# Will this change to a Trainium2 kernel pass its check?

The kernel runs 3 model parts in a row (t5enc, olmod, granited) on the 8 cores of one Trainium2 chip. It is written with Tile and Bass and kept as a source tree under src/, which a build step joins into one file. The check builds it, runs it in the instruction-level simulator with the race detector on, and compares the outputs with a reference. The source before the change passes.

## The change

~~~diff
--- a/src/common/arena.py
+++ b/src/common/arena.py
@@ -1,6 +1,6 @@
 from concourse import bass
 from src.common.base import BF16, F32, P, bytes_of
-from src.common.memory import ALIGN, BANK, ZONES
+from src.common.memory import ALIGN, BANK, BANKS, ZONES
 class Arena:
     def __init__(self, sbuf, psum):
         self.sbuf, self.psum = sbuf, psum
@@ -17,8 +17,10 @@
         return Zone(self, lo + skip, hi)
     def bank(self, name, shape, dtype, n):
         return self.psum.tile(shape, dtype, name=name, offset=BANK * n)
-    def banks(self, *numbers):
-        return Ring(self.bank, numbers)
+    def banks(self, stage):
+        return Ring(self.bank, BANKS[stage])
+    def fixed(self, stage, columns=BANK // 4):
+        return [self.bank(f"bank{n}", [P, columns], F32, n) for n in BANKS[stage]]
 class Zone:
     def __init__(self, arena, lo, hi):
         self.arena, self.next, self.hi = arena, lo, hi
--- a/src/common/memory.py
+++ b/src/common/memory.py
@@ -11,4 +11,17 @@
     ("h", 3328),
 )
 BANK = 2048
+BANKS = {
+    "t5enc start": (3, 4, 5, 6, 7, 0, 1, 2),
+    "t5enc exps": (0, 1),
+    "t5enc products": (2,),
+    "t5enc attention": (3,),
+    "t5enc scores": (4, 6),
+    "t5enc last attention": (4, 5, 6, 7, 3),
+    "t5enc ffn": (0, 1, 2, 3, 4, 5, 6, 7),
+    "olmod transposes": (5, 6, 7),
+    "olmod": (0, 1, 2, 3, 4),
+    "granited keys": (5, 6, 7, 4),
+    "granited": (0, 1, 2, 3),
+}
 
--- a/src/granited/mlp.py
+++ b/src/granited/mlp.py
@@ -2,8 +2,7 @@
 from src.common.matmul import accumulate, side_by_side
 from src.common.norms import by_steps
 from src.granited.config import B, D, EPS
-from src.granited.residual import sum_squares
-from src.granited.rows import pick_rows, x_tile
+from src.granited.residual import pick_rows, sum_squares, x_tile
 def out_proj(L, l):
     y, wo, mix = L.ps.bank("yo"), L.w[l, "o"], L.got["mix", l]
     for t in range(2):
--- a/src/granited/plan.py
+++ b/src/granited/plan.py
@@ -15,7 +15,7 @@
     landings(L, f, last)
     attention(L, h, f)
     mlp(L, g, f)
-    L.ps, L.pk = L.arena.banks(0, 1, 2, 3), L.arena.banks(5, 6, 7, 4)
+    L.pk, L.ps = L.arena.banks("granited keys"), L.arena.banks("granited")
 def slots(L, a, b, c, d, e):
     ring = lambda *places: Ring(L.arena.tile, places)
     q0 = a.take(2 * SLOT)
--- a/src/granited/qkv.py
+++ b/src/granited/qkv.py
@@ -3,7 +3,7 @@
 from src.common.matmul import accumulate, side_by_side
 from src.common.norms import by_exp
 from src.granited.config import B, D, E, KTW, KV
-from src.granited.rows import pick_rows, x_tile
+from src.granited.residual import pick_rows, x_tile
 def new_keys(L):
     L.kt = L.kt_ring.tile([128, 16, KTW], BF16, "kt")
 def prep_keys(L, l, groups):
--- a/src/granited/residual.py
+++ b/src/granited/residual.py
@@ -1,4 +1,4 @@
-from src.common.base import BF16, F32
+from src.common.base import ALU, BF16, F32
 from src.common.evacuate import plus, times
 from src.common.exchange import ONE_ROW
 from src.common.layout import blocks, every
@@ -6,6 +6,13 @@
 from src.common.norms import row_sums, squares, two_summands
 from src.granited.config import B, LAYERS
 ORDER = [(which, l) for l in range(LAYERS) for which in (1, 0)]
+def x_tile(xa, j):
+    return xa[:, j // 2, B * (j % 2) : B * (j % 2) + B]
+def pick_rows(L, by_column, scale, out):
+    junk = L.junk_ring.tile([128, B], F32, "junk")
+    L.nc.vector.scalar_tensor_tensor(
+        junk[:], by_column, scale, L.stack32[:], op0=ALU.mult, op1=ALU.mult, accum_out=out
+    )
 def gain(table, n):
     which, l = ORDER[n]
     return table[:, which, l if which else l + 1, :]
--- a/src/granited/rows.py
+++ /dev/null
@@ -1,10 +0,0 @@
-from src.common.base import ALU, F32
-from src.granited.config import B
-def x_tile(xa, j):
-    return xa[:, j // 2, B * (j % 2) : B * (j % 2) + B]
-def pick_rows(L, by_column, scale, out):
-    junk = L.junk_ring.tile([128, B], F32, "junk")
-    L.nc.vector.scalar_tensor_tensor(
-        junk[:], by_column, scale, L.stack32[:], op0=ALU.mult, op1=ALU.mult, accum_out=out
-    )
-
--- a/src/olmod/oproj.py
+++ /dev/null
@@ -1,41 +0,0 @@
-from src.common.base import BF16, F32, N_CORES
-from src.common.evacuate import copier, plus, scaled, transposed
-from src.common.layout import every, span
-from src.common.matmul import side_by_side
-from src.olmod.config import B, DC
-from src.olmod.rows import bf16_rows, column_halves, norm_of, rows_out
-HALF = DC // 2
-def output_projection(L):
-    chunks = every(L.a_all[:].rearrange("b r n -> b (r n)"), DC)
-    for half in range(2):
-        here = span(half, 1, HALF)
-        ps = L.tp.tile([128, HALF, B], BF16, "tp")
-        bank = [ps[:, k, :] for k in range(HALF)], ps[:]
-        transposed(L.nc, L.mt_all[:, here, :], chunks[here], L.const.ident[:B, :B], bank, half)
-    _, ps = column_halves(L, "ps_y")
-    side_by_side(
-        L.nc, ps, lambda c, n: (L.mt_all[:, c, :], L.wo[:, c, 128 * n : 128 * (n + 1)]), range(DC)
-    )
-    rows_out(L, ps, 0, L.b_mine)
-    L.ex.gather("b", L.b_all[:], L.b_mine[:])
-def residual_on_pe(L):
-    L.ps_x1 = [L.ps.tile([128, HALF, B], F32, "ps_x1") for _ in range(2)]
-    for c, chunk in enumerate(every(L.xn, DC)):
-        L.nc.tensor.matmul(
-            L.ps_x1[c // 8][:, c % 8, :], chunk, L.const.ident[:B, :B],
-            start=c % 8 == 0, stop=False, skip_group_check=True,
-        )
-def first_residual(L):
-    nc = L.nc
-    chunks = every(L.a_all[:].rearrange("b r n -> b (r n)"), DC)
-    norm_of(L, L.r_a[:], L.b_all, L.ss_a[:])
-    nc.vector.tensor_copy(L.a_all[:], bf16_rows(L.b_all))
-    scaled(nc, L.diag[:], L.const.ident_f[:B, :B], L.r_a[:])
-    for half in range(2):
-        here, ps = span(half, 1, HALF), L.ps_x1[half]
-        for k, chunk in enumerate(chunks[here]):
-            nc.tensor.matmul(ps[:, k, :], chunk, L.diag[:], start=False, stop=True, skip_group_check=True)
-        copier(nc, half)(L.x1t[:, here, :], ps[:])
-def first_residual_rows(L):
-    plus(L.nc, L.x1n[:], bf16_rows(L.b_all), L.r_a[:], L.xn[:].rearrange("b (r n) -> b r n", r=N_CORES))
-
--- a/src/olmod/out.py
+++ /dev/null
@@ -1,10 +0,0 @@
-from src.common.base import N_CORES
-from src.common.evacuate import plus
-from src.common.handover import store_rows
-from src.olmod.rows import bf16_rows, norm_of
-def second_residual(L):
-    norm_of(L, L.ss_m[:], L.d_all, L.ss_m[:])
-    res = L.res[:].rearrange("b (r n) -> b r n", r=N_CORES)
-    plus(L.nc, res, bf16_rows(L.d_all), L.ss_m[:], L.x1n[:])
-    store_rows([L.nc.scalar], L.out, L.res)
-
--- a/src/olmod/plan.py
+++ b/src/olmod/plan.py
@@ -27,7 +27,7 @@
     L.v_new = spare("v_new", [NG, HD])
     masks(L, a.zone("h"))
     late_tiles(L, a.zone("f"))
-    L.tp, L.ps = a.banks(5, 6, 7), a.banks(0, 1, 2, 3, 4)
+    L.tp, L.ps = a.banks("olmod transposes"), a.banks("olmod")
 def early_rows(L, z):
     L.xn = z("xn", [D], parts=B)
     L.row_b, L.row_g = z("row_b", [6, 128], parts=1), z("row_g", [2, NL], parts=1)
--- /dev/null
+++ b/src/olmod/residual.py
@@ -0,0 +1,46 @@
+from src.common.base import BF16, F32, N_CORES
+from src.common.evacuate import copier, plus, scaled, transposed
+from src.common.handover import store_rows
+from src.common.layout import every, span
+from src.common.matmul import side_by_side
+from src.olmod.config import B, DC
+from src.olmod.rows import bf16_rows, column_halves, norm_of, rows_out
+HALF = DC // 2
+def output_projection(L):
+    chunks = every(L.a_all[:].rearrange("b r n -> b (r n)"), DC)
+    for half in range(2):
+        here = span(half, 1, HALF)
+        ps = L.tp.tile([128, HALF, B], BF16, "tp")
+        bank = [ps[:, k, :] for k in range(HALF)], ps[:]
+        transposed(L.nc, L.mt_all[:, here, :], chunks[here], L.const.ident[:B, :B], bank, half)
+    _, ps = column_halves(L, "ps_y")
+    side_by_side(
+        L.nc, ps, lambda c, n: (L.mt_all[:, c, :], L.wo[:, c, 128 * n : 128 * (n + 1)]), range(DC)
+    )
+    rows_out(L, ps, 0, L.b_mine)
+    L.ex.gather("b", L.b_all[:], L.b_mine[:])
+def residual_on_pe(L):
+    L.ps_x1 = [L.ps.tile([128, HALF, B], F32, "ps_x1") for _ in range(2)]
+    for c, chunk in enumerate(every(L.xn, DC)):
+        L.nc.tensor.matmul(
+            L.ps_x1[c // 8][:, c % 8, :], chunk, L.const.ident[:B, :B],
+            start=c % 8 == 0, stop=False, skip_group_check=True,
+        )
+def first_residual(L):
+    nc = L.nc
+    chunks = every(L.a_all[:].rearrange("b r n -> b (r n)"), DC)
+    norm_of(L, L.r_a[:], L.b_all, L.ss_a[:])
+    nc.vector.tensor_copy(L.a_all[:], bf16_rows(L.b_all))
+    scaled(nc, L.diag[:], L.const.ident_f[:B, :B], L.r_a[:])
+    for half in range(2):
+        here, ps = span(half, 1, HALF), L.ps_x1[half]
+        for k, chunk in enumerate(chunks[here]):
+            nc.tensor.matmul(ps[:, k, :], chunk, L.diag[:], start=False, stop=True, skip_group_check=True)
+        copier(nc, half)(L.x1t[:, here, :], ps[:])
+def first_residual_rows(L):
+    plus(L.nc, L.x1n[:], bf16_rows(L.b_all), L.r_a[:], L.xn[:].rearrange("b (r n) -> b r n", r=N_CORES))
+def second_residual(L):
+    norm_of(L, L.ss_m[:], L.d_all, L.ss_m[:])
+    plus(L.nc, L.res[:].rearrange("b (r n) -> b r n", r=N_CORES), bf16_rows(L.d_all), L.ss_m[:], L.x1n[:])
+    store_rows([L.nc.scalar], L.out, L.res)
+
--- a/src/olmod/steps.py
+++ b/src/olmod/steps.py
@@ -1,7 +1,7 @@
 from src.common.base import BF16
 from src.common.constants import LN_EXP, SILU, preload
 from src.common.matmul import idle
-from src.olmod import attn, consts, down, loads, mlp, oproj, out, plan, qkv
+from src.olmod import attn, consts, down, loads, mlp, plan, qkv, residual
 from src.olmod.config import AHEAD, DC, EPS, FH, NG, NT, WARM_A, WARM_B, WARM_K, WARM_X, WARM_Z
 def warm(L, n, behind=None):
     idle(L.nc, L.tp.bank("ps_warm"), L.const.zeros, n, behind)
@@ -33,12 +33,12 @@
     consts.gains(L)
     warm(L, WARM_A)
 def output(L):
-    oproj.output_projection(L)
-    oproj.residual_on_pe(L)
-def residual(L):
+    residual.output_projection(L)
+    residual.residual_on_pe(L)
+def first_residual(L):
     warm(L, WARM_B)
     warm(L, WARM_X, L.b_all[:].bitcast(BF16)[:, 0, :8])
-    oproj.first_residual(L)
+    residual.first_residual(L)
 def hidden(L):
     preload(L.nc, SILU)
     mlp.gate_up(L, 0, range(DC))
@@ -59,7 +59,7 @@
     warm(L, WARM_K)
     qkv.rotate_qk(L)
 def settle(L):
-    oproj.first_residual_rows(L)
+    residual.first_residual_rows(L)
     L.ex.settle(L.ss_mine, L.a_mine, L.b_mine, L.z_mine)
     warm(L, WARM_Z)
 def steps(L):
@@ -79,11 +79,11 @@
         "values": lambda: cached_values(L),
         "mix": lambda: mix(L),
         "output": lambda: output(L),
-        "residual": lambda: residual(L),
+        "residual": lambda: first_residual(L),
         "hidden": lambda: hidden(L),
         "down": lambda: down.finish_down(L),
         "settle": lambda: settle(L),
         "sum": lambda: down.sum_partials(L),
-        "result": lambda: out.second_residual(L),
+        "result": lambda: residual.second_residual(L),
     }
 
--- a/src/schedule.py
+++ b/src/schedule.py
@@ -5,7 +5,7 @@
 from src.granited.config import B as GRANITED_ROWS
 from src.olmod import steps as olmod
 from src.olmod.config import B as OLMOD_ROWS
-from src.t5enc import attn, plan
+from src.t5enc import plan
 from src.t5enc import steps as t5enc
 START = """
     B6 T0 U0 B1 T1 U1 B1 K0 T2 R0 K1 E0 R1 U2 E1 T3 K2 R2 E2 U3 T4 K3 R3 U4 E3 T5 K4 R4 K5 E4 U5
@@ -46,11 +46,11 @@
     run("t5enc", START)
     t5enc.late_constants(t5)
     with ex.block(plan.block(t5)):
-        attn.banks(t5)
+        plan.attention_banks(t5)
         run("t5enc", ATTENTION)
-        t5.ring = arena.banks(4, 5, 6, 7, 3)
+        t5.ring = arena.banks("t5enc last attention")
         run("t5enc", LAST_ATTENTION)
-        t5.ring = arena.banks(*range(8))
+        t5.ring = arena.banks("t5enc ffn")
         run("t5enc", FEED_FORWARD)
     with ex.block(ol.block):
         run("olmod", OLMOD)
--- a/src/t5enc/attn.py
+++ b/src/t5enc/attn.py
@@ -6,12 +6,6 @@
 from src.common.softmax import biased_minus, exps, inverse
 from src.t5enc.config import DH, HEADS, N_PB, N_PT, N_SN, NT, T
 from src.t5enc.plan import PB_O, PT_O, SN_O
-def banks(L):
-    a = L.arena
-    L.pt_bank = [a.bank(f"pt{n}", [P, 512], F32, n) for n in range(2)]
-    L.o_bank = a.bank("o", [P, 512], F32, 2)
-    L.ring = a.banks(3)
-    L.s = [a.bank(f"s{n}", [P, 1024], F32, 4 + 2 * n) for n in range(2)]
 def exp_tile(L, n):
     return cut(L.scratch, PB_O + (n % N_PB) * T * 2, [T])
 def exp_t(L, n):
--- a/src/t5enc/plan.py
+++ b/src/t5enc/plan.py
@@ -60,6 +60,10 @@
     L.ssq2, L.rstd2, L.split2 = z("ssq2", [8 * NT], F32), z("rstd2", [NT], F32), z("split2", [2 * NT])
     L.ssq = [sums(f"ssq_in{n}", [8 * 32 * len(group)]) for n, group in enumerate(SSQ_GROUPS)]
     L.colf, L.rowf = sums("colf", [32], F32), sums("rowf", [32], F32)
+def attention_banks(L):
+    a = L.arena
+    L.pt_bank, (L.o_bank,), L.s = a.fixed("t5enc exps"), a.fixed("t5enc products"), a.fixed("t5enc scores", 1024)
+    L.ring = a.banks("t5enc attention")
 def block(L):
     free = [L.land[:, 0 : XT_O // 2], L.scratch[:, SCRATCH // 2 - 16 :]]
     return Block([*free, *(t[:] for t in (*L.xy, *L.ssq))], 4 * NT + len(SSQ_GROUPS))
--- a/src/t5enc/steps.py
+++ b/src/t5enc/steps.py
@@ -7,7 +7,7 @@
     nc = L.nc
     plan.allocate(L)
     L.ffn_counters = Counters(L.tc, "ffn", "pe", "dve", "act", "mul")
-    L.ring = L.arena.banks(3, 4, 5, 6, 7, 0, 1, 2)
+    L.ring = L.arena.banks("t5enc start")
     loads.first(L)
     L.const.first()
     nc.scalar.activation(out=L.junk[:, 0:1], in_=L.const.zeros[:, 0:1], func=ACTF.Exp)
~~~

## Review

The diff moves bank numbers into a table, drops three modules and merges their functions into two residual.py files. Which lines across src/ still call banks, or import rows, oproj, out, residual or attn.banks, and does any line outside the diff keep the old form?

~~~text
$ grep -rnE 'banks\(|\.bank\(|granited\.rows|oproj|import .*\bout\b|\bout\.|residual|_bank\b|x_tile|pick_rows' src
src/olmod/plan.py:30:    L.tp, L.ps = a.banks(5, 6, 7), a.banks(0, 1, 2, 3, 4)
src/olmod/steps.py:4:from src.olmod import attn, consts, down, loads, mlp, oproj, out, plan, qkv
src/olmod/steps.py:7:    idle(L.nc, L.tp.bank("ps_warm"), L.const.zeros, n, behind)
src/olmod/steps.py:36:    oproj.output_projection(L)
src/olmod/steps.py:37:    oproj.residual_on_pe(L)
src/olmod/steps.py:38:def residual(L):
src/olmod/steps.py:41:    oproj.first_residual(L)
src/olmod/steps.py:62:    oproj.first_residual_rows(L)
src/olmod/steps.py:82:        "residual": lambda: residual(L),
src/olmod/steps.py:87:        "result": lambda: out.second_residual(L),
src/olmod/out.py:5:def second_residual(L):
src/olmod/oproj.py:21:def residual_on_pe(L):
src/olmod/oproj.py:28:def first_residual(L):
src/olmod/oproj.py:39:def first_residual_rows(L):
src/schedule.py:29:    granited.load_early mix granited.constants output granited.rope residual hidden down settle sum
src/schedule.py:49:        attn.banks(t5)
src/schedule.py:51:        t5.ring = arena.banks(4, 5, 6, 7, 3)
src/schedule.py:53:        t5.ring = arena.banks(*range(8))
src/common/handover.py:7:    width = out.shape[1] // len(queues)
src/common/arena.py:20:    def banks(self, *numbers):
src/common/softmax.py:18:    if sums.shape[-1] > 1 and out.shape != sums.shape:
src/build.py:29:            out.add(n.name)
src/build.py:36:                out.add(n.id)
src/build.py:38:                out.add(n.name)
src/build.py:194:        out.append(f"# ---- {name}")
src/granited/mlp.py:5:from src.granited.residual import sum_squares
src/granited/mlp.py:6:from src.granited.rows import pick_rows, x_tile
src/granited/mlp.py:8:    y, wo, mix = L.ps.bank("yo"), L.w[l, "o"], L.got["mix", l]
src/granited/mlp.py:10:        pairs = [(wo[:, j, t::2], x_tile(mix, j)) for j in range(16)]
src/granited/mlp.py:14:    nc, xa, gu = L.nc, L.got["xm", l], L.ps.bank("gu")
src/granited/mlp.py:17:        return x_tile(xa, i), L.w[l, f"gu{i // 2}"][:, :, 0, at : at + 128]
src/granited/mlp.py:20:    pick_rows(L, sum_squares(L, "xm", l), 1.0 / D, L.stm[:, 0:1])
src/granited/mlp.py:31:    y, hid = L.ps.bank("yd"), L.got["hid", l]
src/granited/attn.py:7:    sc = L.ps.bank("sc")
src/granited/attn.py:25:    nc, pt = L.nc, L.ps.bank("pt")
src/granited/attn.py:32:    pn = L.ps.bank("pn")
src/granited/attn.py:43:    nc, vsb, mx = L.nc, L.w[l, "v"], L.ps.bank("mx")
src/granited/rows.py:3:def x_tile(xa, j):
src/granited/rows.py:5:def pick_rows(L, by_column, scale, out):
src/granited/consts.py:23:    ps = L.pk.bank("trig")
(93 lines in all)
~~~

The output shows mixed old call sites that the diff rewrites, but it was cut at 40 of 93 lines, so the complete list is not shown. The hits after granited/consts.py line 23 are still missing: which lines there call banks or touch pt_bank, o_bank, ring or the s tiles?

~~~text
$ grep -rnE 'banks\(|\.bank\(|granited\.rows|pt_bank|o_bank|L\.ring|L\.s\[|L\.s\b|attn\.banks|import .*attn|olmod\.out|olmod\.oproj' src/t5enc
src/t5enc/down.py:7:    bank, hid = L.ring.bank(), hid_view(L, i)
src/t5enc/stats.py:11:    bank = L.ring.bank()
src/t5enc/attn.py:9:def banks(L):
src/t5enc/attn.py:11:    L.pt_bank = [a.bank(f"pt{n}", [P, 512], F32, n) for n in range(2)]
src/t5enc/attn.py:12:    L.o_bank = a.bank("o", [P, 512], F32, 2)
src/t5enc/attn.py:13:    L.ring = a.banks(3)
src/t5enc/attn.py:14:    L.s = [a.bank(f"s{n}", [P, 1024], F32, 4 + 2 * n) for n in range(2)]
src/t5enc/attn.py:25:            L.nc.tensor.matmul(L.s[hh][:, lo:hi], q, k, start=True, stop=True)
src/t5enc/attn.py:33:        biased_minus(L.nc, sn, L.s[hh][:, 0:T], L.bias[h][:, c0 : c0 + T], nmax)
src/t5enc/attn.py:37:    view = L.pt_bank[hh][:].bitcast(BF16)
src/t5enc/attn.py:46:            L.o_bank[:, h * (DH + 1) : (h + 1) * (DH + 1)],
src/t5enc/attn.py:50:    o = L.o_bank[:, 0 : HEADS * (DH + 1)].rearrange("p (h d) -> p h d", h=HEADS)
src/t5enc/attn.py:56:    view = L.ring.bank()[:].bitcast(BF16)[:, 0 : 2 * P]
src/t5enc/steps.py:4:from src.t5enc import attn, down, ffn, loads, plan, qkv, stats, wo
src/t5enc/steps.py:10:    L.ring = L.arena.banks(3, 4, 5, 6, 7, 0, 1, 2)
src/t5enc/steps.py:14:    idle(nc, L.ring.bank(), L.const.zeros, 8)
src/t5enc/steps.py:37:            first.extend(L.ring.bank() for _ in range(2))
src/t5enc/steps.py:45:        "B": lambda n: idle(L.nc, L.ring.bank(), L.const.zeros, n),
src/t5enc/ffn.py:25:    bank = L.ring.bank()
src/t5enc/ffn.py:35:    banks = [L.ring.bank() for _ in range(NF)]
src/t5enc/wo.py:9:    view = L.ring.bank()[:].bitcast(BF16)
src/t5enc/wo.py:14:    bank, mix = L.ring.bank(), mix_view(L, i)
src/t5enc/wo.py:32:    bank = L.ring.bank()
src/t5enc/qkv.py:10:    views = [L.ring.bank()[:].bitcast(BF16) for _ in range(2)]
src/t5enc/qkv.py:30:    bank = L.ring.bank()
src/t5enc/qkv.py:58:    bank = L.ring.bank()
~~~

The t5enc list above holds 26 lines and was not cut. The diff edits src/common/arena.py: how do Ring and bank allocate a tile, does ring creation take anything at once, and do the names given to tiles decide any slot or identity?

~~~text
$ cat -n src/common/arena.py | sed -n '1,60p'
1	from concourse import bass
2	from src.common.base import BF16, F32, P, bytes_of
3	from src.common.memory import ALIGN, BANK, ZONES
4	class Arena:
5	    def __init__(self, sbuf, psum):
6	        self.sbuf, self.psum = sbuf, psum
7	        self.zones, at = {}, 0
8	        for name, size in ZONES:
9	            assert size % ALIGN == 0 or name == ZONES[-1][0], name
10	            self.zones[name] = (at, at + size)
11	            at += size
12	    def tile(self, name, shape, dtype, at):
13	        align = None if at % ALIGN else ALIGN
14	        return self.sbuf.tile(shape, dtype, name=name, offset=at, align_bytes=align)
15	    def zone(self, name, skip=0):
16	        lo, hi = self.zones[name]
17	        return Zone(self, lo + skip, hi)
18	    def bank(self, name, shape, dtype, n):
19	        return self.psum.tile(shape, dtype, name=name, offset=BANK * n)
20	    def banks(self, *numbers):
21	        return Ring(self.bank, numbers)
22	class Zone:
23	    def __init__(self, arena, lo, hi):
24	        self.arena, self.next, self.hi = arena, lo, hi
25	    def take(self, size):
26	        at = self.next
27	        self.next += -(-size // 32) * 32
28	        assert self.next <= self.hi, f"{self.next - self.hi} bytes too many"
29	        return at
30	    def __call__(self, name, shape, dtype=BF16, parts=P):
31	        return self.arena.tile(name, [parts, *shape], dtype, self.take(bytes_of(shape, dtype)))
32	    def sub(self, size):
33	        at = self.take(size)
34	        return Zone(self.arena, at, at + size)
35	    def slots(self, size, n):
36	        return [self.take(size) for _ in range(n)]
37	    def ring(self, shape, dtype=BF16, n=2):
38	        return Ring(self.arena.tile, self.slots(bytes_of(shape, dtype), n))
39	class Ring:
40	    def __init__(self, make, places):
41	        self.make, self.places, self.turn = make, list(places), 0
42	    def tile(self, shape, dtype, name):
43	        place = self.places[self.turn % len(self.places)]
44	        self.turn += 1
45	        return self.make(name, shape, dtype, place)
46	    def bank(self, name="bank"):
47	        return self.tile([P, BANK // 4], F32, name)
48	def cut(tile, offset, shape, dtype=BF16):
49	    flat = tile[:, offset // 2 : (offset + bytes_of(shape, dtype)) // 2]
50	    if dtype != BF16:
51	        flat = flat.bitcast(dtype)
52	    names = "abcd"[: len(shape)]
53	    if len(shape) == 1:
54	        return flat
55	    return flat.rearrange(f"p ({' '.join(names)}) -> p {' '.join(names)}", **dict(zip(names[1:], shape[1:])))
56	def backwards(ap):
57	    *outer, (step, n) = ap.ap
58	    return bass.AP(ap.tensor, ap.offset + (n - 1) * step, [*outer, [-step, n]])
~~~

Arena lines 18 to 21 and 39 to 47 showed that a Ring takes no memory when made, and that a tile's PSUM offset comes from its place; of the t5enc hits, the diff rewrites attn.py lines 9 to 14 and steps.py line 10 and leaves the other lines as they are. Two modules named residual now exist, and build.py joins files: how does it rename names, and can residual or first_residual collide?

~~~text
$ cat -n src/build.py | sed -n '1,80p'
1	"""Joins the modules under src/ into the graded kernel file: python src/build.py [output file].
2	
3	The modules import each other as usual, by full path: "from src.common.arena import place", "from src.common import arena".
4	The walk starts at src/main.py. In the joined file each module's top-level names get the module's path as a prefix, so two
5	modules may use the same name. Not supported: "import *", imports of src modules inside a function, look-ups of a
6	module's names by string (globals(), getattr on a module), assignments to another module's names.
7	"""
8	import ast
9	import json
10	import sys
11	from pathlib import Path
12	
13	SRC = Path(__file__).resolve().parent
14	NAME = (SRC / "NAME").read_text().strip()
15	FUNCS = (ast.FunctionDef, ast.AsyncFunctionDef, ast.Lambda)
16	COMPS = (ast.ListComp, ast.SetComp, ast.DictComp, ast.GeneratorExp)
17	
18	
19	def path_of(module):
20	    return SRC.parent / (module.replace(".", "/") + ".py")
21	
22	
23	def bound(nodes):
24	    """Names that these statements bind in their own scope."""
25	    out, todo = set(), list(nodes)
26	    while todo:
27	        n = todo.pop()
28	        if isinstance(n, (ast.FunctionDef, ast.AsyncFunctionDef, ast.ClassDef)):
29	            out.add(n.name)
30	        elif isinstance(n, (ast.Import, ast.ImportFrom)):
31	            out |= {(a.asname or a.name).split(".")[0] for a in n.names}
32	        elif isinstance(n, COMPS):
33	            todo += [x for x in ast.walk(n) if isinstance(x, ast.NamedExpr)]
34	        elif not isinstance(n, ast.Lambda):
35	            if isinstance(n, ast.Name) and not isinstance(n.ctx, ast.Load):
36	                out.add(n.id)
37	            if isinstance(n, (ast.ExceptHandler, ast.MatchAs, ast.MatchStar)) and n.name:
38	                out.add(n.name)
39	            todo += ast.iter_child_nodes(n)
40	    return out
41	
42	
43	class Module:
44	    def __init__(self, name):
45	        self.name, self.text = name, path_of(name).read_text()
46	        self.tree = ast.parse(self.text, str(path_of(name)))
47	        self.prefix = "" if name == "src.main" else name.removeprefix("src.").replace(".", "_") + "__"
48	        self.names, self.modules, self.drop, self.edits, self.strong, self.futures = {}, {}, [], [], set(), []
49	        for n in ast.walk(self.tree):
50	            ours = isinstance(n, ast.ImportFrom) and (n.level or (n.module or "").split(".")[0] == "src")
51	            ours = ours or isinstance(n, ast.Import) and any(a.name.split(".")[0] == "src" for a in n.names)
52	            if ours and (n not in self.tree.body or getattr(n, "level", 0)):
53	                sys.exit(f"{path_of(name)}:{n.lineno}: import src modules at the top of the file, by full path")
54	            if ours:
55	                self.drop.append(n)
56	                for a in n.names:
57	                    if isinstance(n, ast.Import):
58	                        if not a.asname:
59	                            sys.exit(f"{path_of(name)}:{n.lineno}: write 'import {a.name} as x'")
60	                        self.modules[a.asname] = a.name
61	                    elif path_of(f"{n.module}.{a.name}").exists():
62	                        self.modules[a.asname or a.name] = f"{n.module}.{a.name}"
63	                    else:
64	                        self.names[a.asname or a.name] = (n.module, a.name, n.lineno)
65	            elif isinstance(n, ast.ImportFrom) and n.module == "__future__":
66	                self.drop.append(n)
67	        self.own = bound(n for n in self.tree.body if n not in self.drop)
68	        self.imports = list(dict.fromkeys([m for m, _, _ in self.names.values()] + list(self.modules.values())))
69	
70	    def resolve(self, name, at):
71	        if name in self.own:
72	            return self.name, self.prefix + name
73	        if name not in self.names:
74	            sys.exit(f"{at}: {self.name} has no name {name}")
75	        module, there, line = self.names[name]
76	        return load(module).resolve(there, f"{path_of(self.name)}:{line}")
77	
78	    def edit(self, line, col, old, new):
79	        if new != old:
80	            self.edits.append((line, col, old, new))
~~~

The same question goes on into the rest of build.py: in what order are modules put out, are top-level names made unique per module, and how are imports of a module under a name such as residual resolved?

~~~text
$ cat -n src/build.py | sed -n '81,160p'
81	
82	    def visit(self, n, scopes, top):
83	        """scopes: the local names of the enclosing functions; top: whether n runs when the module is loaded."""
84	        local = lambda name: any(name in s for s in scopes)
85	        at = f"{path_of(self.name)}:{getattr(n, 'lineno', 0)}"
86	        if isinstance(n, ast.Attribute) and isinstance(n.value, ast.Name) and n.value.id in self.modules and not local(n.value.id):
87	            assert isinstance(n.ctx, ast.Load) and n.lineno == n.end_lineno, f"{at}: not supported"
88	            home, new = load(self.modules[n.value.id]).resolve(n.attr, at)
89	            self.edits.append((n.lineno, n.col_offset, n.end_col_offset, new))
90	            top and self.strong.add(home)
91	            return
92	        if isinstance(n, ast.Name):
93	            if not local(n.id) and (n.id in self.own or n.id in self.names):
94	                home, new = self.resolve(n.id, at)
95	                self.edit(n.lineno, n.col_offset, n.id, new)
96	                top and self.strong.add(home)
97	            return
98	        if isinstance(n, (ast.Import, ast.ImportFrom)):
99	            if not scopes and self.prefix:
100	                for a in n.names:
101	                    short = (a.asname or a.name).split(".")[0]
102	                    if a.asname or "." not in a.name:
103	                        self.edits.append((a.lineno, a.col_offset, a.end_col_offset, f"{a.name} as {self.prefix}{short}"))
104	                    else:
105	                        self.edits.append((a.lineno, a.col_offset, a.end_col_offset, f"{a.name}, {short} as {self.prefix}{short}"))
106	            return
107	        if isinstance(n, ast.Global):
108	            self.edits.append((n.lineno, n.col_offset, n.end_col_offset, "global " + ", ".join(self.prefix + x for x in n.names)))
109	            return
110	        if isinstance(n, (ast.FunctionDef, ast.AsyncFunctionDef, ast.ClassDef)) and not local(n.name) and n.name in self.own:
111	            line = self.text.split("\n")[n.lineno - 1].encode()
112	            self.edit(n.lineno, line.index(n.name.encode(), line.index(b"class " if isinstance(n, ast.ClassDef) else b"def ", n.col_offset) + 4), n.name, self.prefix + n.name)
113	        if isinstance(n, FUNCS):
114	            a = n.args
115	            args = [*a.posonlyargs, *a.args, *a.kwonlyargs, *filter(None, (a.vararg, a.kwarg))]
116	            outer = [*a.defaults, *filter(None, a.kw_defaults), *getattr(n, "decorator_list", ())]
117	            outer += [x for x in (*(y.annotation for y in args), getattr(n, "returns", None)) if x]
118	            for x in outer:
119	                self.visit(x, scopes, top)
120	            body = n.body if isinstance(n.body, list) else [n.body]
121	            mine = bound(body) | {x.arg for x in args}
122	            mine -= {g for x in ast.walk(n) if isinstance(x, ast.Global) for g in x.names}
123	            inner = [s for s in scopes if not isinstance(s, frozenset)] + [mine]
124	            for x in body:
125	                self.visit(x, inner, False)
126	        elif isinstance(n, ast.ClassDef):
127	            for x in (*n.bases, *n.keywords, *n.decorator_list):
128	                self.visit(x, scopes, top)
129	            for x in n.body:
130	                self.visit(x, [*scopes, frozenset(bound(n.body))], top)
131	        elif isinstance(n, COMPS):
132	            self.visit(n.generators[0].iter, scopes, top)
133	            mine = {x.id for g in n.generators for x in ast.walk(g.target) if isinstance(x, ast.Name)}
134	            inner = [s for s in scopes if not isinstance(s, frozenset)] + [mine]
135	            for x in ast.iter_child_nodes(n):
136	                if x is n.generators[0]:
137	                    for y in (x.target, *x.ifs):
138	                        self.visit(y, inner, top)
139	                else:
140	                    self.visit(x, inner, top)
141	        else:
142	            for x in ast.iter_child_nodes(n):
143	                self.visit(x, scopes, top)
144	
145	    def joined(self):
146	        lines = [x.encode() for x in self.text.rstrip("\n").split("\n")]
147	        for line, col, old, new in sorted(set(self.edits), reverse=True):
148	            end = old if isinstance(old, int) else col + len(old.encode())
149	            lines[line - 1] = lines[line - 1][:col] + new.encode() + lines[line - 1][end:]
150	        for n in self.drop:
151	            lines[n.lineno - 1 : n.end_lineno] = [b""] * (n.end_lineno - n.lineno + 1)
152	        return [x.decode() for x in lines]
153	
154	
155	LOADED = {}
156	
157	
158	def load(name):
159	    if name not in LOADED:
160	        if not path_of(name).exists():
~~~

Lines 43 to 142 of build.py answered it: a top-level name of a module other than src.main gets its module path as prefix, so two residual modules and two first_residual functions stay apart; module order stayed unshown. From the diff's removed files and changed banks signature: which lines in all of src/ still import rows, oproj, out or attn, or call banks?

~~~text
$ grep -rnE '\bbanks\(|\bfrom src\.\S*\.(rows|oproj|out|attn)\b|\bimport .*\b(rows|oproj|out|attn|residual)\b|\battn\.|\boproj\.|\brows\.|residual import' src
src/olmod/down.py:8:from src.olmod.rows import column_halves, gain_half, square_half
src/olmod/plan.py:7:from src.olmod.rows import ROW
src/olmod/plan.py:30:    L.tp, L.ps = a.banks(5, 6, 7), a.banks(0, 1, 2, 3, 4)
src/olmod/steps.py:4:from src.olmod import attn, consts, down, loads, mlp, oproj, out, plan, qkv
src/olmod/steps.py:14:        attn.keys_transpose(L, g)
src/olmod/steps.py:16:            attn.open_scores(L)
src/olmod/steps.py:20:            attn.scores(L, 0)
src/olmod/steps.py:22:            attn.scores(L, 1)
src/olmod/steps.py:23:    attn.scores(L, 2)
src/olmod/steps.py:25:    attn.softmax(L)
src/olmod/steps.py:26:    attn.transpose_weights(L)
src/olmod/steps.py:28:        attn.weighted_values(L, g)
src/olmod/steps.py:30:            attn.denominators(L)
src/olmod/steps.py:32:    attn.mix_to_rows(L)
src/olmod/steps.py:36:    oproj.output_projection(L)
src/olmod/steps.py:37:    oproj.residual_on_pe(L)
src/olmod/steps.py:41:    oproj.first_residual(L)
src/olmod/steps.py:62:    oproj.first_residual_rows(L)
src/olmod/out.py:4:from src.olmod.rows import bf16_rows, norm_of
src/olmod/oproj.py:6:from src.olmod.rows import bf16_rows, column_halves, norm_of, rows_out
src/schedule.py:8:from src.t5enc import attn, plan
src/schedule.py:49:        attn.banks(t5)
src/schedule.py:51:        t5.ring = arena.banks(4, 5, 6, 7, 3)
src/schedule.py:53:        t5.ring = arena.banks(*range(8))
src/common/arena.py:20:    def banks(self, *numbers):
src/granited/mlp.py:5:from src.granited.residual import sum_squares
src/granited/mlp.py:6:from src.granited.rows import pick_rows, x_tile
src/granited/plan.py:18:    L.ps, L.pk = L.arena.banks(0, 1, 2, 3), L.arena.banks(5, 6, 7, 4)
src/granited/steps.py:5:from src.granited import attn, consts, loads, mlp, plan, qkv, residual
src/granited/steps.py:18:    attn.attend(L, l)
src/granited/qkv.py:6:from src.granited.rows import pick_rows, x_tile
src/t5enc/attn.py:9:def banks(L):
src/t5enc/attn.py:13:    L.ring = a.banks(3)
src/t5enc/steps.py:4:from src.t5enc import attn, down, ffn, loads, plan, qkv, stats, wo
src/t5enc/steps.py:10:    L.ring = L.arena.banks(3, 4, 5, 6, 7, 0, 1, 2)
src/t5enc/steps.py:56:        attn.scores(L, u)
src/t5enc/steps.py:57:        attn.softmax(L, u)
src/t5enc/steps.py:59:        attn.transpose_p(L, u, 0)
src/t5enc/steps.py:60:        attn.transpose_p(L, u, 1)
src/t5enc/steps.py:64:        attn.transpose_mix(L, i)
(42 lines in all)
~~~

A hazard left from Arena.fixed in the diff is the tile name: pt0, o and s0 become bank0, bank2 and bank4, while Ring.bank on line 46 of arena.py uses bank. Where does the library's tile call take a name and offset, and does it key or number tiles by that name?

~~~text
$ grep -rnE 'def tile\(|unique_name|name_count|_names|offset: .*None|align_bytes|duplicate|already (exists|allocated)' lib/concourse
(library or docs, not printed)
~~~

The src/ list, 40 of 42 lines, showed rows imported from granited only by mlp.py and qkv.py, both rewritten by the diff, and attn in schedule.py used at line 49. The library list pointed to tile_rust.pyi lines 111 and 128: how are name and offset treated there, and what makes an overlapping tile wait?

~~~text
$ cat -n lib/concourse/tile_rust.pyi | sed -n '95,174p'
(library or docs, not printed)
~~~

The 40 lines also held schedule.py lines 49 to 53, where the attention banks are set and the ring is replaced twice. Read around that hunk of the diff: what runs before and after these switches, and are the bank numbers and their order the same as in the new table?

~~~text
$ cat -n src/schedule.py | sed -n '1,66p'
1	from src.common.handover import keep_rows
2	from src.common.order import see_all
3	from src.common.script import Runner
4	from src.granited import steps as granited
5	from src.granited.config import B as GRANITED_ROWS
6	from src.olmod import steps as olmod
7	from src.olmod.config import B as OLMOD_ROWS
8	from src.t5enc import attn, plan
9	from src.t5enc import steps as t5enc
10	START = """
11	    B6 T0 U0 B1 T1 U1 B1 K0 T2 R0 K1 E0 R1 U2 E1 T3 K2 R2 E2 U3 T4 K3 R3 U4 E3 T5 K4 R4 K5 E4 U5
12	    R5 E5 Q0 V0
13	"""
14	ATTENTION = """
15	    S0 Q2 S1 Q1 P0 V5 S2 V1 P1 V4 S3 V3 P2 S4 V2 P3 S5 A0 Q3 A1 N0 P4 M0 A2 P5 S6 Q4 S7 A3 N1
16	    Q5 P6 M1 S8 A4 Y0 P7 A5 S9 N2 O0 P8 A6 X0 S10 H1 A7 M2 N3 P9 S11 O1
17	"""
18	LAST_ATTENTION = """
19	    A8 M3 A9 N4 P10 Y3 P11 X1 M4 A10 A11 F00 N5 O2 O3 M5
20	"""
21	FEED_FORWARD = """
22	    F01 X2 F02 F03 X3 O4 O5 X4 F04 X5 olmod.allocate olmod.load_qkv G1 olmod.rows G2
23	    olmod.load_keys:2 D0 G3 olmod.load_keys:4 D1 I0 olmod.x W0 G4 olmod.load_keys:5 I1 W1 G5
24	    olmod.load_keys:7 olmod.masks olmod.tables D2 D3 W2 D4 W3 D5 W4 olmod.load_keys:12 W5
25	    olmod.load_values
26	"""
27	OLMOD = """
28	    queries rotate keys load_gate_up values load_down granited.allocate granited.vectors
29	    granited.load_early mix granited.constants output granited.rope residual hidden down settle sum
30	    result
31	"""
32	GRANITED = """
33	    x load:0 tables first_x keys:0,0,1,2 project:0 attend:0 out:0
34	    load:1 mlp:0 tables keys:1,0 down:0 next:1 keys:1,1,2,3 project:1 attend:1 out:1
35	    load:2 mlp:1 tables keys:2,0 down:1 next:2 keys:2,1,2,3 project:2 attend:2 out:2
36	    mlp:2 down:2
37	"""
38	def program(kit, t5, ol, gr):
39	    ex, arena = kit.ex, kit.arena
40	    run = Runner({
41	        "t5enc": t5enc.steps(t5),
42	        "olmod": olmod.steps(ol) | {"x": lambda: keep_rows(kit.nc, plan.out_rows(t5, OLMOD_ROWS), ol.xn[:])},
43	        "granited": granited.steps(gr) | {"x": lambda: granited.take_x(gr, ol.res[0:GRANITED_ROWS, :])},
44	    })
45	    t5enc.open_layer(t5)
46	    run("t5enc", START)
47	    t5enc.late_constants(t5)
48	    with ex.block(plan.block(t5)):
49	        attn.banks(t5)
50	        run("t5enc", ATTENTION)
51	        t5.ring = arena.banks(4, 5, 6, 7, 3)
52	        run("t5enc", LAST_ATTENTION)
53	        t5.ring = arena.banks(*range(8))
54	        run("t5enc", FEED_FORWARD)
55	    with ex.block(ol.block):
56	        run("olmod", OLMOD)
57	    with ex.block(gr.block):
58	        run("granited", GRANITED)
59	        see_all(kit.tc, kit.nc.sync, kit.stream.log, ex.log)
60	        run("granited", "finish")
~~~

The diff moves attn.banks to plan.attention_banks with the tiles made at fixed banks. From the hits at src/t5enc/attn.py lines 9 to 56: which columns of each bank are written and read, and does any reader need the 1024-column shape or an earlier name?

~~~text
$ cat -n src/t5enc/attn.py | sed -n '1,64p'
1	from src.common.arena import cut
2	from src.common.base import BF16, F32, P
3	from src.common.evacuate import times, transposed
4	from src.common.layout import blocks, every
5	from src.common.matmul import accumulate
6	from src.common.softmax import biased_minus, exps, inverse
7	from src.t5enc.config import DH, HEADS, N_PB, N_PT, N_SN, NT, T
8	from src.t5enc.plan import PB_O, PT_O, SN_O
9	def banks(L):
10	    a = L.arena
11	    L.pt_bank = [a.bank(f"pt{n}", [P, 512], F32, n) for n in range(2)]
12	    L.o_bank = a.bank("o", [P, 512], F32, 2)
13	    L.ring = a.banks(3)
14	    L.s = [a.bank(f"s{n}", [P, 1024], F32, 4 + 2 * n) for n in range(2)]
15	def exp_tile(L, n):
16	    return cut(L.scratch, PB_O + (n % N_PB) * T * 2, [T])
17	def exp_t(L, n):
18	    return cut(L.scratch, PT_O + (n % N_PT) * T * 2, [T])
19	def scores(L, u):
20	    i, hp = divmod(u, 2)
21	    for lo, hi in ((0, 512), (512, T)):
22	        for hh in range(2):
23	            rows = slice(DH * hh, DH * hh + DH)
24	            q, k = L.qt[rows, hp, i * P : (i + 1) * P], L.kt[rows, hp, lo:hi]
25	            L.nc.tensor.matmul(L.s[hh][:, lo:hi], q, k, start=True, stop=True)
26	def softmax(L, u):
27	    i, hp = divmod(u, 2)
28	    for hh in range(2):
29	        h, n = 2 * hp + hh, 2 * u + hh
30	        sn = cut(L.scratch, SN_O + (n % N_SN) * T * 4, [T], F32)
31	        nmax = L.nmax[:, n : n + 1]
32	        c0 = (NT - 1 - i) * P
33	        biased_minus(L.nc, sn, L.s[hh][:, 0:T], L.bias[h][:, c0 : c0 + T], nmax)
34	        exps(L.nc, exp_tile(L, n), sn, nmax, scale=-1.0)
35	def transpose_p(L, u, hh):
36	    n = 2 * u + hh
37	    view = L.pt_bank[hh][:].bitcast(BF16)
38	    bank = blocks(view, NT), view[:, 0:T]
39	    transposed(L.nc, exp_t(L, n), blocks(exp_tile(L, n), NT), L.const.ident[:], bank, hh)
40	def attend(L, u):
41	    hp = u % 2
42	    for hh in range(2):
43	        h, pt = 2 * hp + hh, exp_t(L, 2 * u + hh)
44	        accumulate(
45	            L.nc,
46	            L.o_bank[:, h * (DH + 1) : (h + 1) * (DH + 1)],
47	            [(p, L.v[:, b, h, :]) for b, p in enumerate(blocks(pt, NT))],
48	        )
49	def normalize(L, i):
50	    o = L.o_bank[:, 0 : HEADS * (DH + 1)].rearrange("p (h d) -> p h d", h=HEADS)
51	    rinv = L.rinv[:, i, :].unsqueeze(2)
52	    inverse(L.nc, rinv, o[:, :, DH : DH + 1])
53	    mix = L.mixq[i % 2][:].rearrange("p (h d) -> p h d", h=HEADS)
54	    times(L.nc, mix, o[:, :, 0:DH], rinv.broadcast_to([P, HEADS, DH]))
55	def transpose_mix(L, i):
56	    view = L.ring.bank()[:].bitcast(BF16)[:, 0 : 2 * P]
57	    transposed(L.nc, L.mixt[i % 2][:], every(L.mixq[i % 2], 2), L.flip[:], (blocks(view, 2), view))
~~~

tile_rust.pyi lines 111 to 129 showed separate name, uniquify (on by default), tag and offset arguments but not what makes an overlapping tile wait; schedule.py and attn.py showed equal bank numbers and columns. Does the Tile documentation say how uniquify and the default tag treat bank next to bank0, and what a tile at an explicit offset waits on?

~~~text
$ grep -rnE 'uniquif|unique name|same name|name=.*tag|tag.*default|explicit offset|offset=|overlap' docs
(library or docs, not printed)
~~~

Lines 81 to 152 of build.py left the module order open, and the default argument BANK // 4 in the diff's Arena.fixed is evaluated when the class is loaded. From line 155 on: does a name used at load time force its module, here memory, to be written before arena?

~~~text
$ cat -n src/build.py | sed -n '155,215p'
155	LOADED = {}
156	
157	
158	def load(name):
159	    if name not in LOADED:
160	        if not path_of(name).exists():
161	            sys.exit(f"no such module: {name}")
162	        LOADED[name] = Module(name)
163	        for m in LOADED[name].imports:
164	            load(m)
165	    return LOADED[name]
166	
167	
168	def main():
169	    load("src.main")
170	    for m in LOADED.values():
171	        for n in m.tree.body:
172	            if n not in m.drop:
173	                m.visit(n, [], True)
174	
175	    def needs(a, b, seen):  # whether loading a needs b loaded first
176	        seen.add(a)
177	        return any(x == b or (x not in seen and needs(x, b, seen)) for x in LOADED[a].strong - {a})
178	
179	    order, begun = [], set()
180	
181	    def place(name):
182	        begun.add(name)
183	        m = LOADED[name]
184	        for x in (*m.imports, *sorted(m.strong)):
185	            if x not in begun and (x in m.strong or not any(needs(x, y, set()) for y in begun - set(order))):
186	                place(x)
187	        order.append(name)
188	
189	    for name in ["src.main", *LOADED]:
190	        if name not in begun:
191	            place(name)
192	    out, where = ['"""Built by src/build.py from the modules under src/: edit those."""', "from __future__ import annotations"], []
193	    for name in order:
194	        out.append(f"# ---- {name}")
195	        where.append((len(out), name.replace(".", "/") + ".py"))
196	        out += LOADED[name].joined()
197	    target = Path(sys.argv[1]) if len(sys.argv) > 1 else SRC.parent / f"tile_{NAME}.py"
198	    text = "\n".join(out) + "\n"
199	    compile(text, str(target), "exec")
200	    target.write_text(text)
201	    Path("lines_" + target.name + ".json").write_text(json.dumps(where))
202	    print(f"{target.name}: {len(order)} modules, {len(out)} lines")
203	
204	
205	if __name__ == "__main__":
206	    main()
~~~

build.py lines 96, 119 and 185 showed that a name used at load time makes its module strong and placed first. Page 02-tile.md lines 48 to 61 showed that tiles at offsets may overlap, that Tile adds the waits, and that the tag matters without an offset; line 273 shows a tensor name with a numeric suffix. uniquify itself stayed unshown. Does the check agree with passes?

## Verdict

1. The change puts PSUM bank numbers in BANKS, makes the t5enc attention banks with Arena.fixed, and merges or moves Python modules.
2. Bank sharing: the attention tiles were banks 0, 1, then 2, then 4 and 6 with 1024 columns (attn.py 11 to 14). The table and attention_banks give the same offsets, shapes and order; the ring on bank 3 takes nothing when made (arena.py 39 to 45). The other entries repeat schedule.py 51 and 53, t5enc/steps.py 10, olmod/plan.py 30 and granited/plan.py 18; swapping L.pk and L.ps there swaps both sides. Closed.
3. Lost wait: before and now, the first write to a tile placed by offset waits for the last use of the tiles written before it on the same bytes (02-tile.md 48). Creation stays at schedule.py 49, inside the same block. Closed.
4. Tile names: pt0, o, s0 become bank0, bank2, bank4. Tags decide slots where no offset is given (02-tile.md 50), and these tiles have offsets. Whether uniquify could make the Ring name bank meet bank0 was not read; open, weighed as unlikely.
5. Modules: prefixes separate equal names (build.py 47), and BANK as a default argument forces memory first (lines 96, 119, 185). rows is imported from granited in mlp.py and qkv.py, both rewritten, in the 40 of 42 printed lines; two lines remain unseen.
6. The moved bodies keep their instructions and order. The heaviest risk is the name, and it likely comes out harmless.

Forecast: passes.

## The check

~~~text
tile_stack_t5enc_olmod_granited.py: 50 modules, 2173 lines
Relative error of output 0 in the simulator: 4.387e-03
Relative error of output 1 in the simulator: 6.627e-03
Relative error of output 2 in the simulator: 7.485e-03
1 passed
~~~

## What the pass rests on

The check passed, so the answer agreed with it. The choice on which the safety rests most is that the attention ring's bank in the BANKS table differs from the fixed banks. In 02-tile.md, what happens to a tile used again after an overlapping one was written?

~~~text
$ cat -n docs/trainium-docs/programming-models/02-tile.md | sed -n '44,72p'
(library or docs, not printed)
~~~

transpose_mix and normalize, which attn.py lines 49 to 57 define, the ATTENTION script in schedule.py calls by letter. Which letters in t5enc/steps.py stand for attend, normalize and transpose_mix, and which steps besides take a bank from the ring?

~~~text
$ grep -rnE '"[A-Z]": |attn\.|qkv\.|wo\.|def ' src/t5enc/steps.py
6:def open_layer(L):
22:def late_constants(L):
33:def start_steps(L):
35:    def project_k(i):
38:            qkv.first_k(L, first, 0, KT_D // 2)
40:            qkv.first_k(L, first, KT_D // 2, KT_D)
41:            evacs.extend(lambda n=n, bank=bank: qkv.scale_qk(L, 1, n, bank) for n, bank in enumerate(first))
43:            evacs.append(qkv.project_qk(L, 1, i))
45:        "B": lambda n: idle(L.nc, L.ring.bank(), L.const.zeros, n),
46:        "T": lambda i: qkv.transpose_x(L, i),
47:        "U": lambda i: qkv.row_stats(L, i),
48:        "R": lambda i: stats.row_broadcast(L, L.split[:, 2 * i : 2 * i + 2], L.rb[:, i * P : (i + 1) * P]),
49:        "K": project_k,
50:        "E": lambda i: evacs.pop(0)(),
51:        "Q": lambda i: qkv.project_qk(L, 0, i)(),
52:        "V": lambda b: qkv.project_v(L, b)(),
54:def attention_steps(L):
55:    def unit(u):
56:        attn.scores(L, u)
57:        attn.softmax(L, u)
58:    def transposes(u):
59:        attn.transpose_p(L, u, 0)
60:        attn.transpose_p(L, u, 1)
61:    def arrive_mix(i, hold=False):
63:    def mix(i):
64:        attn.transpose_mix(L, i)
69:        "S": unit,
70:        "P": transposes,
71:        "A": lambda u: attn.attend(L, u),
72:        "N": lambda i: attn.normalize(L, i),
73:        "M": mix,
74:        "H": lambda i: arrive_mix(i, hold=True),
75:        "Y": lambda i: wo.residual_t(L, i),
76:        "V": lambda b: qkv.project_v(L, b)(),
77:        "Q": lambda i: qkv.project_qk(L, 0, i)(),
78:        "O": lambda i: wo.project_o(L, i),
79:        "X": lambda i: wo.send_xy(L, i),
81:def feed_forward_steps(L):
83:    def up(i, j):
99:    def unit(i):
(47 lines in all)
~~~

The table is now in src/common/memory.py, as the diff shows. How do the lines of BANKS read in the changed tree, and does the entry for t5enc attention occur once?

~~~text
$ cat -n src/common/memory.py | sed -n '1,30p'
1	ALIGN = 256
2	ZONES = (
3	    ("shared", 2560),
4	    ("a", 35584),
5	    ("b", 24576),
6	    ("c", 20480),
7	    ("d", 40960),
8	    ("e", 49152),
9	    ("f", 24576),
10	    ("g", 11264),
11	    ("h", 3328),
12	)
13	BANK = 2048
14	BANKS = {
15	    "t5enc start": (3, 4, 5, 6, 7, 0, 1, 2),
16	    "t5enc exps": (0, 1),
17	    "t5enc products": (2,),
18	    "t5enc attention": (3,),
19	    "t5enc scores": (4, 6),
20	    "t5enc last attention": (4, 5, 6, 7, 3),
21	    "t5enc ffn": (0, 1, 2, 3, 4, 5, 6, 7),
22	    "olmod transposes": (5, 6, 7),
23	    "olmod": (0, 1, 2, 3, 4),
24	    "granited keys": (5, 6, 7, 4),
25	    "granited": (0, 1, 2, 3),
26	}
~~~

The 26 lines show one t5enc attention entry on line 18. The steps list gave A as attend, N as normalize, M as transpose_mix, Q as project_qk and V as project_v; Y, O and X call wo.py, where the earlier hits show ring banks taken at lines 9, 14 and 32. Among the earlier hits are also qkv.py lines 30 and 58: does project_qk take a bank there and write it on the tensor engine?

~~~text
$ cat -n src/t5enc/qkv.py | sed -n '22,66p'
22	    scale(0, 8)
23	    for j in range(8, 8 + acts):
24	        L.nc.scalar.activation(L.xt[:, j, tokens], blocks[j], ACTF.Copy, scale=L.g_af[:, j : j + 1])
25	    scale(8 + acts, 16)
26	def row_stats(L, i):
27	    squares(L.nc, L.junk[:], L.x[i][:], accum_out=L.ssx[:, i : i + 1])
28	    rstd_of(L, L.ssx[:, i : i + 1], L.rstd[:, i : i + 1], L.split[:, 2 * i : 2 * i + 2])
29	def project_qk(L, which, i):
30	    bank = L.ring.bank()
31	    w, xt = L.w_qkv[which], L.xt[:, :, i * P : (i + 1) * P]
32	    for m in range(2):
33	        cols = slice(m * P, (m + 1) * P)
34	        accumulate(L.nc, bank[:, cols], [(w[:, k, cols], xt[:, k, :]) for k in range(KT_D)])
35	    return lambda: scale_qk(L, which, i, bank)
36	def scale_qk(L, which, i, bank):
37	    out = (L.qt, L.kt)[which][:, :, i * P : (i + 1) * P]
38	    ps = bank[:, 0 : 2 * P].rearrange("p (m t) -> p m t", m=2)
39	    rb = L.rb[:, i * P : (i + 1) * P].unsqueeze(1).broadcast_to([P, 2, P])
40	    if which == 0:
41	        L.nc.vector.scalar_tensor_tensor(out, backwards(ps), 0.125, backwards(rb), ALU.mult, ALU.mult)
42	    else:
43	        times(L.nc, out, ps, rb)
44	def first_k(L, banks, lo, hi):
45	    for k0 in range(lo, hi, 4):
46	        for i, bank in enumerate(banks):
47	            for m in range(2):
48	                cols = slice(m * P, (m + 1) * P)
49	                accumulate(
50	                    L.nc,
51	                    bank[:, cols],
52	                    [(L.w_qkv[1][:, k, cols], L.xt[:, k, i * P : (i + 1) * P]) for k in range(k0, k0 + 4)],
53	                    start=(k0 == 0 and m == 0),
54	                    stop=(k0 + 4 == KT_D and m == 1),
55	                    skip_group_check=True,
56	                )
57	def project_v(L, b):
58	    bank = L.ring.bank()
59	    xt = L.xt[:, :, b * P : (b + 1) * P]
60	    accumulate(L.nc, bank[:, 0:DC], [(xt[:, k, :], L.w_qkv[2][:, k, :]) for k in range(KT_D)])
61	    return lambda: scaled(
62	        L.nc, L.v[:, b, :, 0:DH], bank[:, 0:DC].rearrange("p (h d) -> p h d", h=HEADS), L.rstd[:, b : b + 1]
63	    )
~~~

Lines 29 to 35 of qkv.py answered yes: project_qk takes a ring bank at line 30 and accumulates into it at line 34. In schedule.py the order is A0, Q3, A1, N0, and later A8 to A11 and N5. With the attention ring on bank 2 beside o_bank, does the build find a cycle of waits at a ring tile such as that of Q3?

The safety rests on the entry t5enc attention being bank 3, a bank that no fixed attention tile holds. o_bank, on bank 2, is made once and used from A0 to N5. If the ring also takes bank 2, the tile of Q3, after A0, must wait for the last use of o_bank in N5. But the scores of row block 3, in S6 and S7, need the queries of Q3, and the attend steps A6 and A7 need those scores, and they precede N5. The waits form a cycle, so the kernel should deadlock at the build.

~~~diff
--- a/src/common/memory.py
+++ b/src/common/memory.py
@@ -15,7 +15,7 @@
     "t5enc start": (3, 4, 5, 6, 7, 0, 1, 2),
     "t5enc exps": (0, 1),
     "t5enc products": (2,),
-    "t5enc attention": (3,),
+    "t5enc attention": (2,),
     "t5enc scores": (4, 6),
     "t5enc last attention": (4, 5, 6, 7, 3),
     "t5enc ffn": (0, 1, 2, 3, 4, 5, 6, 7),
~~~

Deadlock at the build: Tile's scheduler reports a deadlock of tile slots on core 0, with a ring tile named bank on PSUM bank 2 waiting for the release of the o_bank tile, named bank2. No simulation runs.

~~~text
tile_stack_t5enc_olmod_granited.py: 50 modules, 2173 lines
E   concourse.bass_interp.DeadlockException: Deadlock detected!
E   Tile wq_1997 (needed by I-9808, InstRemoteWaitInc from src/common/stream.py:29) is waiting for a slot of tag 'offset=2560 bytes=8192 bufs=1 align_bytes=256' of pool 'sbuf' (bufs=1); all of that tag's slots are held by w_o_124.
E   Tile bank_1013 (needed by I-1014, InstMatmult from src/common/matmul.py:4) is waiting for a slot of tag 'offset=4096 bytes=2048 bufs=1 align_bytes=32' of pool 'psum' (bufs=1); all of that tag's slots are held by bank2_736.
E   If the tiles on a line above must be live at the same time, raise bufs= for their tag or give some of them another tag.
E   If tiles on the same bytes must be live at the same time, give one of them other bytes, for example with offset= or a larger ring window.
Core 0 deadlocked waiting for tile slot wq_1997 (space=SB, bytes=1048576, tag=Some("offset=2560 bytes=8192 bufs=1 align_bytes=256_sbuf_95")) in I-9808
Core 0 deadlocked waiting for tile slot bank_1013 (space=PSUM, bytes=262144, tag=Some("offset=4096 bytes=2048 bufs=1 align_bytes=32_psum_98")) in I-1014
(cores stuck: [0]; every core's waits and its program are in check.log)
1 failed
~~~

## Why

The BANKS table in src/common/memory.py repeats, stage by stage, the bank numbers of the old calls in their order, and Arena.fixed places the five attention tiles at their earlier offsets and shapes. The pass agrees with this but does not isolate the table from the moved modules. The second run changes one entry: with the attention ring on bank 2, the build deadlocks, bank_1013 waiting for the slot at offset 4096 held by bank2_736, the o_bank tile. That fits the forecast cycle: Q3's ring tile waits for o_bank, used until N5, while A6 and A7, before N5, need the scores of S6 and S7, which need Q3. The message names no step. In these runs, the attention ring held on bank 3 and deadlocked the build on o_bank's bank 2.

Read before the verdict: src/common/arena.py:1-60, src/build.py:1-80, src/build.py:81-160, lib/concourse/tile_rust.pyi:95-174, src/schedule.py:1-66, src/t5enc/attn.py:1-64, src/build.py:155-215.
